# Will this change to a Trainium2 kernel pass its check?

The kernel runs 3 model parts in a row (gpt2xl, stablelm, starcoder3) on the 8 cores of one Trainium2 chip. It is written with Tile and Bass and kept as a source tree under src/, which a build step joins into one file. The check builds it, runs it in the instruction-level simulator with the race detector on, and compares the outputs with a reference. The source before the change passes.

## The change

~~~diff
--- a/src/schedule.py
+++ b/src/schedule.py
@@ -84,9 +84,10 @@
     exchanges.send_y0(m, x)
 def ahead(m, x):
     low, high = m.bank[0:4], m.bank[4:8]
-    block(m, x, 5, high, lambda s: project3.load(m, s))
+    block(m, x, 5, high)
     with section(m, "ahead") as s:
         ready = ahead2.hidden(m, s, m.bank[0:3])
+        project3.load(m, s, ready[0])
         first = ahead2.down(m, s, 0, (m.bank[3], m.bank[4]), ready)
         second = ahead2.down(m, s, 1, (m.bank[5], m.bank[6]), ready)
         first(s)
@@ -95,9 +96,9 @@
         second(s)
     enter3.gather_parts(m, x, 1)
     block(m, x, 2, low, lambda s: (enter3.selectors(m, s), down2.select(m, s, m.hid2, slice(64, 192))))
-    m.todo.add(hidden2.units(m, m.bank[5:8]))
+    block(m, x, 3, high)
+    m.todo.add(hidden2.units(m, m.bank[5:8]) + down2.units(m, (m.bank[7], m.bank[5], m.bank[6])))
 def starcoder3_enter(m, x):
-    low, high = m.bank[0:4], m.bank[4:8]
     with section(m, "rows3") as s:
         mark = enter3.sums(m, s, m.bank[4])
         m.todo.fill(s)
@@ -110,23 +111,35 @@
         m.todo.flush(s)
     project3.scatter(m, x)
     down2.scatter_a(m, x)
-    block(m, x, 3, high)
-    block(m, x, 4, low)
+    block(m, x, 4, m.bank[0:4])
+    with section(m, "finish_b") as s:
+        keys3.load(m, s, m.V3, "v_past")
+        weights(m, s, [(m.wo3, "starcoder3_w_o")])
+        m.todo.fill(s, 5)
+        finish.run(m, s, (2, 3, 4, 5), m.bank[0:4], c1.CHUNKS)
+        m.todo.fill(s, 3)
+        m.todo.flush(s)
+    exchanges.gather_rest(m, x)
+    with section(m, "own3") as s:
+        m.todo.fill(s, 3)
+        enter3.own_columns(m, s)
+        m.stream.load(s, m.bo3w, [(m.bo3w, m.ins["starcoder3_b_o"][None, :].partition_broadcast(24))])
+    down2.scatter_b(m, x, 0)
+    with section(m, "down2") as s:
+        m.todo.fill(s)
+        m.todo.flush(s)
+    down2.scatter_b(m, x, 1)
 def starcoder3_attend(m, x):
     past, new = m.bank[1:3], m.bank[3]
     with section(m, "scores3") as s:
-        turned = rotary3.key(m, s)
-        q = rotary3.query(m, s, m.bank[0])
-        keys3.load(m, s, m.V3, "v_past", q)
-        weights(m, s, [(m.wo3, "starcoder3_w_o")])
-        m.todo.fill(s)
-        views, marks = scores3.past_scores(m, s, q, past)
-        m.todo.fill(s)
-        new_mark = scores3.new_scores(m, s, rotary3.key_columns(m, s, m.bank[4], turned), new)
-        m.todo.fill(s)
-        m.todo.flush(s)
         m.act.tick(m.nc.scalar.activation(m.warm, m.minus_half, mybir.ActivationFunctionType.Exp))
         s.last(m.act, m.warm, m.minus_half)
+        turned = rotary3.key(m, s)
+        views, marks = scores3.past_scores(m, s, rotary3.query(m, s, m.bank[0]), past)
+        new_mark = scores3.new_scores(m, s, rotary3.key_columns(m, s, m.bank[4], turned), new)
+        m.sp.wait(new_mark)
+    exchanges.store_y0(m)
+    exchanges.store_rest(m)
     with section(m, "values3") as s:
         mark = scores3.minus_max(m, s, views, marks, new_mark, new, past, m.bank[0])
         warm.keep(m, s, m.bank[5], 3)
@@ -134,31 +147,16 @@
         warm.keep(m, s, m.bank[5], 2)
         values3.run(m, s, marks, m.bank[4], m.bank[0])
     values3.gather(m, x)
-    with section(m, "finish_b") as s:
-        m.todo.fill(s, 2)
-        finish.run(m, s, (2, 3, 4, 5), m.bank[0:4], c1.CHUNKS)
-        m.todo.fill(s, 3)
-    exchanges.gather_rest(m, x)
-    exchanges.store_y0(m)
 def starcoder3_leave(m, x):
-    m.todo.add(down2.units(m, (m.bank[5], m.bank[6], m.bank[7])))
-    for n in range(2):
-        with section(m, f"down2_{n}") as s:
-            if not n:
-                enter3.own_columns(m, s)
-                m.stream.load(s, m.bo3w, [(m.bo3w, m.ins["starcoder3_b_o"][None, :].partition_broadcast(24))])
-            m.todo.fill(s, 2)
-            m.todo.flush(s)
-        down2.scatter_b(m, x, n)
+    with section(m, "finish2") as s:
+        down2.finish(m, s, m.bank[0])
+        warm.keep(m, s, m.bank[5], 8)
+    down2.send(m, x)
     with section(m, "output3") as s:
         output3.run(m, s, m.bank[4])
     output3.gather(m, x)
-    with section(m, "finish2") as s:
-        down2.finish(m, s, m.bank[0])
-    down2.send(m, x)
-    exchanges.store_rest(m)
+    down2.store(m)
     output3.store(m)
-    down2.store(m)
 def phase(m, sems, outs, *stages):
     with exchange.opened(m, outs, sems) as cc:
         x = exchange.Phase(m, cc)
--- a/src/starcoder3/project.py
+++ b/src/starcoder3/project.py
@@ -1,8 +1,8 @@
 from src.common import gemm
 from src.starcoder3 import config as c
-def load(m, s):
+def load(m, s, *after):
     short = [m.ins["starcoder3_" + n].rearrange("(g p j) n -> p g (j n)", g=6, j=4) for n in ("w_k", "w_v")]
-    ready = m.stream.load(s, m.w3s, [(m.w3s[:, i].rearrange("p (g j) n -> p g (j n)", j=4), w) for i, w in enumerate(short)])
+    ready = m.stream.load(s, m.w3s, [(m.w3s[:, i].rearrange("p (g j) n -> p g (j n)", j=4), w) for i, w in enumerate(short)], *after)
     w_q = m.ins["starcoder3_w_q"].rearrange("(g p j) n -> p g j n", g=6, j=4)
     m.stream.load(s, m.w3, [(m.w3[:, 4 * g:4 * g + 4, 0:384], w_q[:, g]) for g in range(6)])
     copied = key_value_weights(m, s, ready)
~~~

## Review

The change moves project3.load from the section down5 to a later place in the section ahead, brings finish_b, the own columns (own3) and the down2 chunks forward, and drops q from keys3.load. What do lines 1 to 80 of src/schedule.py hold, and which banks do they use?

~~~text
$ cat -n src/schedule.py | sed -n '1,80p'
1	from concourse import mybir
2	from src.common import consts, exchange, warm
3	from src.common.lines import section
4	from src.common.stream import tiled
5	from src.gpt2xl import attention, down, exchanges, finish, front, head24, loads, norm2, pads, project, up, vectors
6	from src.gpt2xl import config as c1
7	from src.stablelm import ahead as ahead2
8	from src.stablelm import config as c2
9	from src.stablelm import down as down2
10	from src.stablelm import enter as enter2
11	from src.stablelm import hidden as hidden2
12	from src.starcoder3 import constants as constants3
13	from src.starcoder3 import enter as enter3
14	from src.starcoder3 import keys as keys3
15	from src.starcoder3 import output as output3
16	from src.starcoder3 import project as project3
17	from src.starcoder3 import rotary as rotary3
18	from src.starcoder3 import scores as scores3
19	from src.starcoder3 import values as values3
20	def weights(m, s, names, *after):
21	    for dst, name in names:
22	        m.stream.load(s, dst, tiled(dst, m.ins[name]), *after)
23	def prologue(m):
24	    front.start(m)
25	    vectors.first(m)
26	    consts.make(m)
27	    scratch = m.mixT.rearrange("p k t -> p (k t)")
28	    consts.pick(m, scratch[:, 0:128].rearrange("p (r a) -> p r a", r=8))
29	    constants3.pick8(m, scratch[:, 128:192].rearrange("p (r a) -> p r a", r=8))
30	    constants3.make(m)
31	    pads.first(m)
32	def gpt2xl_attention(m, x):
33	    head24.gather(m, x)
34	    state = ({}, {}, {})
35	    attention.run_a(m, state)
36	    exchanges.scatter_mix(m, x, 0)
37	    attention.run_b(m, state)
38	    exchanges.scatter_mix(m, x, 1)
39	    with section(m, "own") as s:
40	        project.residual(m, s)
41	        constants3.signed_sine(m, s)
42	    with section(m, "b_down") as s:
43	        loads.bias_down(m, s)
44	    with section(m, "head24") as s:
45	        head24.attend(m, s, m.bank[0:5])
46	def gpt2xl_middle(m, x):
47	    with section(m, "project") as s:
48	        mixT = project.turned(m, s, m.bank[0:2])
49	        keys3.load(m, s, m.Kn, "k_past", m.pe.mark())
50	        hidden2.gate_weights(m, s)
51	        pads.repeated(m, s)
52	        mark = project.multiply(m, s, mixT, m.bank[2:6])
53	        norm2.run(m, s, mark, m.bank[6:8] + m.bank[0:2])
54	    exchanges.gather_h2(m, x)
55	    with section(m, "keys") as s:
56	        norm2.with_bias(m, s)
57	        keys3.turn(m, s, m.bank[2:6])
58	def gpt2xl_up(m):
59	    def loads_of_the_next(mark):
60	        weights(m, s, [(m.wd2, "stablelm_w_down")], mark)
61	        hidden2.up_weights(m, s)
62	        down2.load_selectors(m, s)
63	    with section(m, "up1") as s:
64	        up.run(m, s, 1, m.bank[0:4], ((0, 1, 2, 3), (4, 5, 6)), loads_of_the_next)
65	def block(m, x, b, banks, before=None):
66	    with section(m, f"down{b}") as s:
67	        if before:
68	            before(s)
69	        down.run(m, s, b, banks)
70	    exchanges.scatter_part(m, x, b)
71	def gpt2xl_down(m, x):
72	    low, high = m.bank[0:4], m.bank[4:8]
73	    block(m, x, 0, high)
74	    block(m, x, 1, low)
75	    with section(m, "up0") as s:
76	        up.run(m, s, 0, high, [(f,) for f in range(4)])
77	        mark = finish.run(m, s, (0, 1), low, c2.STATS, enter2.statistics(m, s))
78	        centred = enter2.centre(m, s, mark)
79	        down2.residual(m, s, centred[0])
80	        down2.select(m, s, m.hidA, slice(0, 64))
~~~

Lines 1 to 80 show block at 65 to 70, keys3.load for m.Kn after m.pe.mark() at 49, and low and high banks at 72. What stands in lines 80 to 159 of src/schedule.py?

~~~text
$ cat -n src/schedule.py | sed -n '80,159p'
80	        down2.select(m, s, m.hidA, slice(0, 64))
81	        up.run(m, s, 0, high, [(f,) for f in range(4, 7)])
82	        enter2.turn(m, s, centred, low[0])
83	    enter2.gather(m, x)
84	    exchanges.send_y0(m, x)
85	def ahead(m, x):
86	    low, high = m.bank[0:4], m.bank[4:8]
87	    block(m, x, 5, high, lambda s: project3.load(m, s))
88	    with section(m, "ahead") as s:
89	        ready = ahead2.hidden(m, s, m.bank[0:3])
90	        first = ahead2.down(m, s, 0, (m.bank[3], m.bank[4]), ready)
91	        second = ahead2.down(m, s, 1, (m.bank[5], m.bank[6]), ready)
92	        first(s)
93	    enter3.gather_parts(m, x, 0)
94	    with section(m, "ahead_b") as s:
95	        second(s)
96	    enter3.gather_parts(m, x, 1)
97	    block(m, x, 2, low, lambda s: (enter3.selectors(m, s), down2.select(m, s, m.hid2, slice(64, 192))))
98	    m.todo.add(hidden2.units(m, m.bank[5:8]))
99	def starcoder3_enter(m, x):
100	    low, high = m.bank[0:4], m.bank[4:8]
101	    with section(m, "rows3") as s:
102	        mark = enter3.sums(m, s, m.bank[4])
103	        m.todo.fill(s)
104	        mark = enter3.spread(m, s, mark, m.bank[0])
105	        m.todo.fill(s)
106	        mark = enter3.centre(m, s, mark, m.bank[0])
107	        h3 = enter3.turn(m, s, mark, m.bank[1])
108	        m.todo.fill(s)
109	        project3.run(m, s, h3, m.bank[2])
110	        m.todo.flush(s)
111	    project3.scatter(m, x)
112	    down2.scatter_a(m, x)
113	    block(m, x, 3, high)
114	    block(m, x, 4, low)
115	def starcoder3_attend(m, x):
116	    past, new = m.bank[1:3], m.bank[3]
117	    with section(m, "scores3") as s:
118	        turned = rotary3.key(m, s)
119	        q = rotary3.query(m, s, m.bank[0])
120	        keys3.load(m, s, m.V3, "v_past", q)
121	        weights(m, s, [(m.wo3, "starcoder3_w_o")])
122	        m.todo.fill(s)
123	        views, marks = scores3.past_scores(m, s, q, past)
124	        m.todo.fill(s)
125	        new_mark = scores3.new_scores(m, s, rotary3.key_columns(m, s, m.bank[4], turned), new)
126	        m.todo.fill(s)
127	        m.todo.flush(s)
128	        m.act.tick(m.nc.scalar.activation(m.warm, m.minus_half, mybir.ActivationFunctionType.Exp))
129	        s.last(m.act, m.warm, m.minus_half)
130	    with section(m, "values3") as s:
131	        mark = scores3.minus_max(m, s, views, marks, new_mark, new, past, m.bank[0])
132	        warm.keep(m, s, m.bank[5], 3)
133	        marks = scores3.exponentials(m, s, views, mark, new, past)
134	        warm.keep(m, s, m.bank[5], 2)
135	        values3.run(m, s, marks, m.bank[4], m.bank[0])
136	    values3.gather(m, x)
137	    with section(m, "finish_b") as s:
138	        m.todo.fill(s, 2)
139	        finish.run(m, s, (2, 3, 4, 5), m.bank[0:4], c1.CHUNKS)
140	        m.todo.fill(s, 3)
141	    exchanges.gather_rest(m, x)
142	    exchanges.store_y0(m)
143	def starcoder3_leave(m, x):
144	    m.todo.add(down2.units(m, (m.bank[5], m.bank[6], m.bank[7])))
145	    for n in range(2):
146	        with section(m, f"down2_{n}") as s:
147	            if not n:
148	                enter3.own_columns(m, s)
149	                m.stream.load(s, m.bo3w, [(m.bo3w, m.ins["starcoder3_b_o"][None, :].partition_broadcast(24))])
150	            m.todo.fill(s, 2)
151	            m.todo.flush(s)
152	        down2.scatter_b(m, x, n)
153	    with section(m, "output3") as s:
154	        output3.run(m, s, m.bank[4])
155	    output3.gather(m, x)
156	    with section(m, "finish2") as s:
157	        down2.finish(m, s, m.bank[0])
158	    down2.send(m, x)
159	    exchanges.store_rest(m)
~~~

Lines 80 to 159 show m.V3 was loaded after q at line 120 and finish_b after values3.gather. Hazards so far: SBUF overlap of m.V3 with live tiles, the collective order and the todo units. Where are the tiles V3, wo3, w3, w3s and bo3w placed and used in src?

~~~text
$ grep -rnE '\b(V3|wo3|w3|w3s|bo3w|Kn|K3|wd3)\b' src
src/starcoder3/output.py:10:    pairs = [(one, m.x3own), (one, m.bo3w)] + [(m.mixc[:, h, :], m.wo3[:, h, :]) for h in range(24)]
src/starcoder3/values.py:17:            nc.tensor.matmul(out[:, cols], m.V3[:, a, j, :], m.P3[:, j, cols], start=j == 0, stop=False)
src/starcoder3/values.py:23:    s.last(m.pe, m.V3, m.vnb, mix.f32)
src/starcoder3/project.py:5:    ready = m.stream.load(s, m.w3s, [(m.w3s[:, i].rearrange("p (g j) n -> p g (j n)", j=4), w) for i, w in enumerate(short)])
src/starcoder3/project.py:7:    m.stream.load(s, m.w3, [(m.w3[:, 4 * g:4 * g + 4, 0:384], w_q[:, g]) for g in range(6)])
src/starcoder3/project.py:15:        mark = m.pool.tick(m.nc.gpsimd.tensor_copy(m.w3[:, :, 384 + 32 * i:416 + 32 * i], m.w3s[:, i]))
src/starcoder3/project.py:16:    s.last(m.pool, m.w3, m.w3s)
src/starcoder3/project.py:19:    pairs = [(m.ident[0:24, 0:24], m.b3w)] + [(m.h3T[:, k, :], m.w3[:, k, :]) for k in range(c.KT)]
src/starcoder3/plan.py:6:    m.Kn = p("Kn", "E", 0, [128, c.PAIRS, c.NJ, 128])
src/starcoder3/plan.py:7:    m.V3 = p("V3", "B", 3584, [128, c.PAIRS, c.NJ, 128])
src/starcoder3/plan.py:8:    m.w3 = p("w3", "B", 0, [128, c.KT, 448])
src/starcoder3/plan.py:9:    m.w3s = p("w3s", "E", 13312, [128, 2, c.KT, 32])
src/starcoder3/plan.py:13:    m.wo3 = p("wo3", "B", 21504, [128, c.KT, 384])
src/starcoder3/plan.py:54:    m.bo3w = p("bo3w", "C", 5632, [24, 384])
src/starcoder3/keys.py:8:    flat, out = (t.rearrange("p a j e -> p (a j) e") for t in (m.Kn, m.KT3))
src/starcoder3/keys.py:15:        s.last(m.pe, bank.f32, m.Kn, m.ident)
src/schedule.py:49:        keys3.load(m, s, m.Kn, "k_past", m.pe.mark())
src/schedule.py:120:        keys3.load(m, s, m.V3, "v_past", q)
src/schedule.py:121:        weights(m, s, [(m.wo3, "starcoder3_w_o")])
src/schedule.py:149:                m.stream.load(s, m.bo3w, [(m.bo3w, m.ins["starcoder3_b_o"][None, :].partition_broadcast(24))])
src/gpt2xl/front.py:5:         "V3 v3 L V4 v4 B0 l V5 v5 B1 B2").split()
~~~

The grep shows m.w3 at B offset 0, m.V3 at B 3584, m.wo3 at B 21504, m.w3s at E 13312 and m.bo3w at C 5632 in src/starcoder3/plan.py. Which tiles does the plan of stablelm put in any region?

~~~text
$ grep -rnE 'p\(f?"[A-Za-z0-9_{}]+", "[A-Z]"' src/stablelm
src/stablelm/plan.py:5:    m.wg = p("wg", "C", 0, [128, c.KT, 640])
src/stablelm/plan.py:6:    m.wu = p("wu", "C", 20480, [128, c.KT, 640])
src/stablelm/plan.py:7:    m.wgu = p("wgu", "C", 40960, [128, c.KT, 128])
src/stablelm/plan.py:8:    m.wd2 = p("wd2", "A", 0, [128, c.FT, c.D])
src/stablelm/plan.py:9:    m.sel = p("sel", "G", 14976, [96, c.NA + c.NB])
src/stablelm/plan.py:10:    m.xhatl = p("xhatl", "E", 8192, [96, c.D])
src/stablelm/plan.py:11:    m.gained = p("gained", "E", 12288, [128, 256], F32)
src/stablelm/plan.py:12:    m.h1own = [p(f"h1own{j}", "G", 13952 + 512 * j, [128, c.KT, 16]) for j in range(2)]
src/stablelm/plan.py:13:    m.h1T = p("h1T", "E", 0, [128, 16, 256])
src/stablelm/plan.py:14:    m.siluA = p("siluA", "G", 5376, [128, c.FT, c.NA], F32)
src/stablelm/plan.py:15:    m.hidA = p("hidA", "F", 11136, [128, c.FT, c.NA])
src/stablelm/plan.py:16:    m.partA = [p(f"partA{n}", "F", 2048 * n, [64, c.D // 2]) for n in range(2)]
src/stablelm/plan.py:17:    m.recvA = p("recvA", "F", 12672, [64, c.D])
src/stablelm/plan.py:18:    m.hid2 = p("hid2", "G", 5376, [128, c.FT, c.NB])
src/stablelm/plan.py:19:    m.silu = [p(f"silu{i}", "G", 6912 + 512 * i, [128, c.NB], F32) for i in range(2)]
src/stablelm/plan.py:20:    m.part2 = [p(f"part2{n}", "B", 2048 * n, [128, 1024]) for n in range(2)]
src/stablelm/plan.py:21:    m.recvB = p("recvB", "E", 8192, [128, c.D])
src/stablelm/plan.py:22:    m.y1 = p("y1own", "C", 0, [24, c.D])
src/stablelm/plan.py:23:    m.st2 = p("st2", "K", 1824, [96, 5, 6], F32)
src/stablelm/plan.py:24:    m.mv2 = p("mv2", "K", 2272, [96, 4], F32)
~~~

The plans show m.part2 at B 0 and B 2048, each [128, 1024], so the second tile may reach B 4096 while m.V3 starts at B 3584. Where in src/common are fill and flush defined?

~~~text
$ grep -rnE '^\s*(def|class) ' src/common
src/common/flip.py:4:def transposes(m, s, src, tiles, banks, split, *ready):
src/common/flip.py:21:def scaled(m, s, flipped, dst, gains, biases, *free, first=None):
src/common/flip.py:37:def copied(m, s, line, dst, ps, mark, bank, *free):
src/common/norm.py:4:def stats(m, s, src, chunks, st, mv, ready, again=0):
src/common/norm.py:10:def aggregate(m, s, st, mv, n, mark, again=0):
src/common/norm.py:18:def scales(m, s, mv, eps, mark, bias=True):
src/common/norm.py:30:def centred(m, s, line, out, src, mv, *ready):
src/common/warm.py:1:def keep(m, s, bank, n, *ready):
src/common/backlog.py:2:class Backlog:
src/common/backlog.py:3:    def __init__(self):
src/common/backlog.py:5:    def add(self, units):
src/common/backlog.py:7:    def fill(self, s, n=1):
src/common/backlog.py:12:    def flush(self, s):
src/common/arena.py:16:class Bank:
src/common/arena.py:17:    def __init__(self, nc, n):
src/common/arena.py:21:class Arena:
src/common/arena.py:22:    def __init__(self, nc):
src/common/arena.py:28:    def place(self, name, zone, at, shape, dtype=BF16):
src/common/gemm.py:2:def chain(m, s, out, bank, pairs, *ready, later=None):
src/common/gemm.py:12:def _listed(m, s, banks, pairs):
src/common/gemm.py:18:def twins(m, s, rows, cols, bank, pairs, *ready, later=None):
src/common/gemm.py:28:def beside(m, s, rows, cols, banks, chains, *ready, later=None):
src/common/gemm.py:41:def summed(m, s, out, low, high, tmp, mark, bank):
src/common/lines.py:2:class Line:
src/common/lines.py:3:    def __init__(self, m, name, engine, step=1):
src/common/lines.py:6:    def tick(self, inst):
src/common/lines.py:10:    def wait(self, *marks):
src/common/lines.py:16:    def mark(self):
src/common/lines.py:18:    def settle(self):
src/common/lines.py:20:class Section:
src/common/lines.py:21:    def __init__(self, m, serial):
src/common/lines.py:23:    def last(self, line, *tensors):
src/common/lines.py:27:    def fill(self, done):
src/common/lines.py:35:def section(m, name):
src/common/lines.py:43:def make(m):
src/common/stream.py:3:class Stream:
src/common/stream.py:4:    def __init__(self, m):
src/common/stream.py:8:    def load(self, s, dst, parts, *after, reads=(), by=None):
src/common/stream.py:18:def tiled(dst, src):
src/common/tables.py:3:def place(m):
(54 lines in all)
~~~

How does Backlog in src/common/backlog.py carry units from section to section, and in what order and number do fill and flush run them?

~~~text
$ cat -n src/common/backlog.py | sed -n '1,30p'
1	from collections import deque
2	class Backlog:
3	    def __init__(self):
4	        self.units, self.late = deque(), None
5	    def add(self, units):
6	        self.units += units
7	    def fill(self, s, n=1):
8	        for _ in range(min(n, len(self.units))):
9	            follow = self.units.popleft()(s)
10	            self.flush(s)
11	            self.late = follow
12	    def flush(self, s):
13	        if self.late:
14	            self.late(s)
15	        self.late = None
~~~

Backlog keeps one queue. The plan puts m.part2 at B 0 and 2048, and part2[1] reaches past the start of m.V3 at B 3584. Which lines of src/stablelm/down.py write and read m.part2?

~~~text
$ cat -n src/stablelm/down.py | sed -n '1,80p'
1	from functools import partial
2	import ml_dtypes
3	import numpy as np
4	from concourse import bass, mybir
5	from src.common import flip, gemm
6	from src.common.consts import rows_of
7	from src.stablelm import config as c
8	ALU = mybir.AluOpType
9	OWN = slice(64, 96)
10	def load_selectors(m, s):
11	    table = np.zeros((8, 32, c.NA + c.NB), np.float32)
12	    for r in range(8):
13	        for a in range(16):
14	            table[r, a, 16 * r + a if r < 4 else 64 + 16 * r + a] = 1
15	            if r < 4:
16	                table[r, 16 + a, 64 + 16 * r + a] = 1
17	    t = m.nc.inline_tensor(table.astype(ml_dtypes.bfloat16), "t_selectors")
18	    m.stream.load(s, m.sel, [(m.sel[OWN, :], t[bass.ds(m.pid, 1)].rearrange("r p n -> (r p) n"))])
19	def residual(m, s, ready):
20	    m.pool.wait(ready)
21	    m.pool.tick(m.nc.gpsimd.tensor_copy(m.wd2[OWN, 5, 0:c.DIN], m.y0[OWN, :]))
22	    m.pool.tick(m.nc.gpsimd.tensor_copy(m.wd2[OWN, 5, c.DIN:c.D], m.y0[OWN, 0:c.D - c.DIN]))
23	    s.last(m.pool, m.wd2, m.y0)
24	def select(m, s, hid, cols):
25	    mark = m.pool.tick(m.nc.gpsimd.tensor_copy(hid[OWN, 5, :], m.sel[OWN, cols]))
26	    s.last(m.pool, hid, m.sel)
27	    return mark
28	def chunk(m, n, bank, s):
29	    m.todo.flush(s)
30	    a, ps = 512 * n, bank.f32[:, 0:512]
31	    pairs = [(m.hid2[0:c.drows(f), f, :], m.wd2[0:c.drows(f), f, a:a + 512]) for f in range(c.FT)]
32	    mark = gemm.chain(m, s, ps, bank, pairs, later={4: m.silu_free[0], 5: m.silu_free[1]})
33	    return lambda s: flip.copied(m, s, (m.dve, m.act)[n % 2], m.part2[n // 2][:, a % 1024:a % 1024 + 512], ps, mark, bank)
34	def units(m, banks):
35	    return [partial(chunk, m, n, banks[n % len(banks)]) for n in range(4)]
36	def scatter_a(m, x):
37	    x.scatter("R (S a) n -> S (R a) n", *((m.recvA[:, 1024 * n:1024 * n + 1024], m.partA[n]) for n in range(2)))
38	def scatter_b(m, x, n):
39	    x.scatter("R (S a) n -> S (R a) n", (m.recvB[:, 1024 * n:1024 * n + 1024], m.part2[n]))
40	def finish(m, s, bank):
41	    m.pe.wait(*bank.freed)
42	    for k, (lhsT, src) in enumerate(((m.pick8[0:64, 16:48], m.recvA), (rows_of(m, 8, 32), m.recvB))):
43	        for g in range(4):
44	            inst = m.nc.tensor.matmul(bank.f32[32 * g:32 * g + 32, :], lhsT, src[:, 512 * g:512 * g + 512], start=not k, stop=k == 1,
45	                                      tile_position=(0, 32 * g))
46	    mark = m.pe.tick(inst)
47	    s.last(m.pe, m.pick, m.pick8, m.recvA, m.recvB, bank.f32)
48	    marks = [flip.copied(m, s, (m.dve, m.act)[g % 2], m.y1[:, 512 * g:512 * g + 512], bank.f32[32 * g:32 * g + 24, :], mark, bank)
49	             for g in range(4)]
50	    bank.freed = tuple(marks)
51	def send(m, x):
52	    x.gather("R a n -> S (R a) n", (m.y1a, m.y1[0:8, :]), (m.y1b, m.y1[8:24, :]))
53	def store(m):
54	    for to, src in ((0, m.y1a), (64, m.y1b[64:128, :]), (128, m.y1b[0:64, :])):
55	        m.nc.sync.dma_start(m.outs[1][to:to + 64, :], src, cond=m.pid == 0, max_dma_last_dim=2048)
~~~

src/stablelm/down.py line 33 writes m.part2[n // 2] columns; for n = 3 that is columns 512 to 1023 of part2[1], bytes B 3072 to 4096 against m.V3 from B 3584. How many units does hidden2.units in src/stablelm/hidden.py return, so in which section does unit n = 3 now run?

~~~text
$ cat -n src/stablelm/hidden.py | sed -n '1,70p'
1	from functools import partial
2	from concourse import mybir
3	from src.common import gemm
4	from src.common.stream import tiled
5	from src.stablelm import config as c
6	ACT = mybir.ActivationFunctionType
7	ALU = mybir.AluOpType
8	def gate_weights(m, s):
9	    m.stream.load(s, m.wg, tiled(m.wg, m.ins["stablelm_w_gate"][:, 0:640]))
10	def up_weights(m, s):
11	    g, u = m.ins["stablelm_w_gate"], m.ins["stablelm_w_up"]
12	    m.stream.load(s, m.wu, tiled(m.wu, u[:, 0:640]))
13	    m.stream.load(s, m.wgu, tiled(m.wgu[:, :, 0:64], g[:, 640:704]) + tiled(m.wgu[:, :, 64:128], u[:, 640:704]))
14	def units(m, banks):
15	    chains = [(f, up) for f in range(c.FT) for up in (False, True)][:2 * c.FT - 1]
16	    return [partial(chain, m, f, up, banks[n % len(banks)]) for n, (f, up) in enumerate(chains)]
17	def chain(m, f, up, bank, s):
18	    w, cols = (m.wgu, slice(0, 128)) if f == 5 else (m.wu if up else m.wg, slice(128 * f, 128 * f + 128))
19	    ps, tmp, r = bank.f32[:, 0:c.NB], m.silu[f % 2], c.frows(f)
20	    mark = gemm.chain(m, s, ps, bank, [(w[:, k, cols], m.h1T[:, 4:12, 16 * k:16 * k + 16]) for k in range(c.KT)])
21	    def follow(s):
22	        if not up:
23	            m.act.wait(mark, *m.silu_free[f % 2])
24	            m.silu_ready[f % 2] = m.act.tick(m.nc.scalar.activation(tmp[0:r, :], ps[0:r, :], ACT.Silu))
25	            bank.freed = (m.silu_ready[f % 2],)
26	            s.last(m.act, bank.f32, tmp)
27	        if up or f == 5:
28	            m.dve.wait(mark, m.silu_ready[f % 2])
29	            for here, there in ((slice(0, 64), slice(64, 128)), (slice(64, 128), slice(0, 64))):
30	                inst = m.nc.vector.tensor_tensor(m.hid2[0:r, f, there], tmp[0:r, here], ps[128 - r:128, here], ALU.mult)
31	            d = m.dve.tick(inst)
32	            bank.freed, m.silu_free[f % 2] = (d,), (d,)
33	            s.last(m.dve, bank.f32, tmp, m.hid2)
34	    return follow
~~~

With c.FT likely 6, hidden2.units at line 15 returns 11 units; rows3 takes 3 and finish_b 5 + 3, so the down2 chunks 0 to 2 run in own3 and chunk 3 in down2, after m.V3 is loaded in finish_b. The code of m.V3 placement names c.PAIRS and c.NJ, and m.hid2 and m.wd2 name c.FT. What values do the configurations give to PAIRS, NJ and FT?

~~~text
$ grep -rnE '\b(PAIRS|NJ|FT|KT|D|NA|NB|DIN|T|NS)\b.* = ' src
src/starcoder3/config.py:1:T, D, DIN = 24, 3072, 2048
src/starcoder3/config.py:2:KT = 24
src/starcoder3/config.py:4:PAIRS, NJ = 6, 11
src/starcoder3/config.py:5:NS = 72
src/gpt2xl/config.py:1:T, D, HD, SLOTS = 768, 1600, 64, 3
src/gpt2xl/config.py:3:KT = 13
src/gpt2xl/config.py:7:FT = 7
src/stablelm/config.py:1:T, D, DIN = 192, 2048, 1600
src/stablelm/config.py:2:NA, NB = 64, 128
src/stablelm/config.py:3:KT = 16
src/stablelm/config.py:5:FT = 6
~~~

V3 is 6*11*128*2 = 16896 bytes from B 3584, so bytes 3584 to 4096 are its a = 0, j = 0 and 1, and part2[1] ends at B 4096. The printed plan proves the overlap of V3 and part2[1]. What does src/starcoder3/values.py read from m.V3, and which wait stands before it?

~~~text
$ cat -n src/starcoder3/values.py | sed -n '1,45p'
1	from concourse import mybir
2	from src.common import gemm
3	from src.starcoder3 import config as c
4	ALU = mybir.AluOpType
5	def run(m, s, marks, total, mix):
6	    nc = m.nc
7	    out = mix.f32
8	    m.pe.wait(*marks, *mix.freed)
9	    pairs = [(m.ones, m.P3[:, j, :]) for j in range(c.NJ)] + [(m.ones[0:3, :], m.pnew)]
10	    m.dve.wait(gemm.chain(m, s, total.f32[:, 0:72], total, pairs))
11	    rs = m.dve.tick(nc.vector.reciprocal(m.rs, total.f32[:, 0:72]))
12	    total.freed = (rs,)
13	    s.last(m.dve, total.f32)
14	    for a in range(c.PAIRS):
15	        cols = slice(12 * a, 12 * a + 12)
16	        for j in range(c.NJ):
17	            nc.tensor.matmul(out[:, cols], m.V3[:, a, j, :], m.P3[:, j, cols], start=j == 0, stop=False)
18	        g = 128 * (a // 3)
19	        inst = nc.tensor.matmul(out[:, cols], m.vnb[:, g:g + 128], m.pnew[:, cols], start=False, stop=True)
20	    m.dve.wait(m.pe.tick(inst), rs)
21	    mark = m.dve.tick(nc.vector.tensor_tensor(m.mixT3, out[:, 0:72], m.rs, ALU.mult))
22	    mix.freed = (mark,)
23	    s.last(m.pe, m.V3, m.vnb, mix.f32)
24	    s.last(m.dve, m.mixT3, m.rs, mix.f32)
25	def gather(m, x):
26	    x.gather("R p n -> S p R n", (m.mixall, m.mixT3))
~~~

values3 at line 17 reads m.V3[:, 0, 0:2, :], which share bytes with part2[1], with waits on marks of the P3 values, after chunk 3 of part2 has been written over them. Which lines in lib/concourse name a check that a memory read finds bytes written through the same tensor?

~~~text
$ grep -rnE '(uninitialized|unwritten|written by (a|an)other|belongs to another|other tensor'"'"'s|now another|overwritten).*(read|tensor|memory)|read.*(uninitialized|unwritten|other tensor|another tensor)' lib/concourse
(library or docs, not printed)
~~~

The grep pointed to lines 453 to 465 of lib/concourse/bass_interp_rust.pyi: reads of unwritten bytes or of another tensor's bytes raise by default. The moved stores and gathers are the other open order: scatter_b and gather_rest now run in starcoder3_enter. Which stages share a phase in src/schedule.py, and how many semaphores does each phase get?

~~~text
$ cat -n src/schedule.py | sed -n '155,215p'
155	    output3.gather(m, x)
156	    with section(m, "finish2") as s:
157	        down2.finish(m, s, m.bank[0])
158	    down2.send(m, x)
159	    exchanges.store_rest(m)
160	    output3.store(m)
161	    down2.store(m)
162	def phase(m, sems, outs, *stages):
163	    with exchange.opened(m, outs, sems) as cc:
164	        x = exchange.Phase(m, cc)
165	        for stage in stages:
166	            stage(m, x)
167	        assert x.used == sems, x.used
168	def run(m):
169	    prologue(m)
170	    front.run(m)
171	    with section(m, "vectors") as s:
172	        consts.turned(m, s, m.stage1c, m.cols1, 30, 33, m.bank[6])
173	        consts.turned(m, s, m.stage2, m.cols2, 0, 32, m.bank[7])
174	        constants3.gains(m, s, m.bank[5])
175	    phase(m, 5, [m.mixown, m.K24, m.V24], gpt2xl_attention)
176	    phase(m, 3, m.h2T, gpt2xl_middle)
177	    gpt2xl_up(m)
178	    phase(m, 5, [*m.recv[0:2], m.h1T, m.y0all], gpt2xl_down)
179	    phase(m, 15, [*m.recv[2:6], m.p16, m.p8, m.q72, m.kn, m.vn, m.mixall, m.recvA, m.recvB, m.y0rest, m.y1a, m.y1b, m.y2],
180	          ahead, starcoder3_enter, starcoder3_attend, starcoder3_leave)
~~~

Lines 162 to 180 of src/schedule.py put all four stages in one phase of 15 semaphores, with m.recvB and m.y0rest among its shared outs, and the change only reorders their exchanges. The weighing risk is V3 bytes overwritten by part2[1]; does the run stop at the V3 read of values3?

## Verdict

1. The change loads m.V3 in finish_b and runs the four stablelm down2 chunks (own3, down2) before scores3 and values3.
2. Placement: src/starcoder3/plan.py line 7 puts V3 at B 3584, 6*11*128*2 = 16896 bytes. src/stablelm/plan.py line 20 puts part2[1] at B 2048, 1024*2 bytes, so it ends at B 4096. The shared bytes are 3584 to 4096: V3[:, 0, 0:2, :].
3. Before: the chunks were added in starcoder3_leave (line 144), after values3 had read V3.
4. Now: hidden2.units gives 2*6 - 1 = 11 units. rows3 takes 3, finish_b 5 + 3, own3 chunks 0 to 2, down2 chunk 3. Chunk 3 (down.py line 33) writes columns 512 to 1023 of part2[1], B 3072 to 4096, over the loaded V3.
5. values.py line 17 then reads V3[:, 0, 0:2, :]: load, overwrite, read. By default the simulator raises at a read of bytes whose latest write went through another tensor.
6. Closed: the phase keeps its 15 exchanges, with recvB and y0rest among its shared outs (schedule.py line 179). Queue order of the early stores was not followed to its end and stays open, with less weight.

Forecast: bad read.

## The check

~~~text
tile_stack_gpt2xl_stablelm_starcoder3.py: 46 modules, 1821 lines
E   concourse.bass_interp.WorkerFailure: Worker process crashed during simulation: 1 (exit code 1), 2 (exit code 1), 3 (exit code 1), 4 (exit code 1), 5 (exit code 1), 6 (exit code 1), 7 (exit code 1), 8 (exit code 1)
E   Worker 1 raised RuntimeError: Attempt to read data for sbuf tensor timed_kernel/V3_218 (id: 131) accessed memory that's potentially conflicting with
E     - timed_kernel/part21_211 (debug: Some(OpDebugInfo(OpDebugInfoData { op_name: None, tensorizer_id: None, filename: Some("tile_stack_gpt2xl_stablelm_starcoder3.py"), lineno: Some(37), bass_funcname: Some("common_arena__Arena.place"), kernel_name: Some("test_tile_stack_gpt2xl_stablelm_starcoder3:timed_kernel"), 
E    [len(self.mem_ids) = 182]
E   caused by RuntimeError: in instruction I-3600: OpDebugInfo(OpDebugInfoData { op_name: None, tensorizer_id: None, filename: Some("tile_stack_gpt2xl_stablelm_starcoder3.py"), lineno: Some(1418), bass_funcname: Some("starcoder3_values__run"), kernel_name: Some("test_tile_stack_gpt2xl_stablelm_starcoder3:timed_kernel"), 
E   (The other workers' errors are in this exception's `raised`, and on stderr.)
1 failed
~~~

## Finding the cause

The output names V3 read in starcoder3_values__run and part21, the second part2 tile, as the conflict. A shift of V3 to B 4096 would end at 4096 + 16896 = 20992, below wo3 at 21504. Which other tiles of src lie in zone B, and does one of them start or live between 20480 and 20992?

~~~text
$ grep -rnE '"B"|B=|ZONE|\bB[, ]+[0-9]{3,}' src
src/starcoder3/plan.py:7:    m.V3 = p("V3", "B", 3584, [128, c.PAIRS, c.NJ, 128])
src/starcoder3/plan.py:8:    m.w3 = p("w3", "B", 0, [128, c.KT, 448])
src/starcoder3/plan.py:13:    m.wo3 = p("wo3", "B", 21504, [128, c.KT, 384])
src/starcoder3/plan.py:29:    m.q3 = p("q3", "B", 0, [24, 448], F32)
src/starcoder3/plan.py:30:    m.q3low = p("q3low", "B", 1792, [24, 448], F32)
src/starcoder3/plan.py:35:    m.mixall = p("mixall", "B", 41504, [128, 8, 72])
src/common/arena.py:5:ZONE = dict(
src/common/arena.py:7:    B=41_600,
src/common/arena.py:32:        start = ZONE[zone] + at
src/gpt2xl/front.py:61:                    half = int(step[0] == "B")
src/gpt2xl/plan.py:29:    m.wup = p("wup", "B", 0, [128, c.KT, c.FF])
src/gpt2xl/plan.py:30:    m.wdn = p("wdn", "B", 21504, [128, 6, c.D])
src/gpt2xl/plan.py:31:    m.wdn6 = p("wdn6", "B", 40704, [128, 400])
src/stablelm/plan.py:20:    m.part2 = [p(f"part2{n}", "B", 2048 * n, [128, 1024]) for n in range(2)]
~~~

The grep over src shows zone B holds w3, q3, q3low, wup and part2 below 21504 beside V3, and wo3, wdn, wdn6 and mixall from 21504 on; w3 spans 24*448*2 = 21504 and is read in rows3. Does V3 at B 4096 remove the conflict that the simulator named?

The message names a read of V3 in starcoder3_values__run that meets part21, which is part2[1]. V3 starts at B 3584 (src/starcoder3/plan.py line 7) and part2[1] covers B 2048 to 4096 (src/stablelm/plan.py line 20), so 512 bytes are shared. The change moves keys3.load of m.V3 to finish_b and the four down2 chunks to own3 and down2, ahead of values3. Chunk 3 (src/stablelm/down.py line 33) writes B 3072 to 4096 over the loaded V3[:, 0, 0:2, :], which values.py line 17 then reads. In the old order the chunks came after values3. V3 at B 4096 ends at 20992, short of wo3 at 21504, so part2 and V3 can be live together.

~~~diff
--- a/src/starcoder3/plan.py
+++ b/src/starcoder3/plan.py
@@ -4,7 +4,7 @@
     p = m.arena.place
     m.KT3 = p("KT3", "A", 24576, [128, c.PAIRS, c.NJ, 128])
     m.Kn = p("Kn", "E", 0, [128, c.PAIRS, c.NJ, 128])
-    m.V3 = p("V3", "B", 3584, [128, c.PAIRS, c.NJ, 128])
+    m.V3 = p("V3", "B", 4096, [128, c.PAIRS, c.NJ, 128])
     m.w3 = p("w3", "B", 0, [128, c.KT, 448])
     m.w3s = p("w3s", "E", 13312, [128, 2, c.KT, 32])
     m.b3w = p("b3w", "E", 13312, [24, 448])
~~~

The kernel likely passes: V3 no longer shares a byte with part2, its load still follows the reads of w3, and the order of the early loads, chunks and scatters stays as the change set it. The likeliest other result is a second conflict further on.

~~~text
tile_stack_gpt2xl_stablelm_starcoder3.py: 46 modules, 1821 lines
Relative error of output 0 in the simulator: 3.959e-03
Relative error of output 1 in the simulator: 5.808e-03
Relative error of output 2 in the simulator: 6.412e-03
1 passed
~~~

## Why

In src/starcoder3/plan.py m.V3 started at B 3584, while m.part2[1] in src/stablelm/plan.py covers B 2048 to 4096, so the two shared 512 bytes. The change loads V3 in finish_b and runs the last down2 chunk in the section down2, before values3. That chunk writes columns 512 to 1023 of part2[1], B 3072 to 4096, over the start of the loaded V3. The run stopped at a read of V3 in starcoder3_values__run and named part21. With the change kept and only V3 moved to B 4096 the check passed, which bears out the overlap.

In this kernel the shared bytes passed while the part2 chunks came after the values3 read of V3, failed once the last chunk stood between the load of V3 and that read, and the new order passed with separate bytes.

Read before the verdict: src/schedule.py:1-80, src/schedule.py:80-159, src/common/backlog.py:1-30, src/stablelm/down.py:1-80, src/stablelm/hidden.py:1-70, src/starcoder3/values.py:1-45, src/schedule.py:155-215.
